# Will this change to a Trainium2 kernel pass its check?

The kernel runs 3 model parts in a row (switch, bloom560, glmedge) on the 8 cores of one Trainium2 chip. It is written with Tile and Bass and kept as a source tree under src/, which a build step joins into one file. The check builds it, runs it in the instruction-level simulator with the race detector on, and compares the outputs with a reference. The source before the change passes.

## The change

~~~diff
--- a/src/bloom560/load.py
+++ b/src/bloom560/load.py
@@ -6,9 +6,9 @@
         st.load(a.wraw2, a.wraw2[:, i, :, :], w[0:768, :].rearrange("(p k) c -> p k c", p=128))
         st.load(a.wext2, a.wext2[0:42, i, :, :], w[768:1020, :].rearrange("(p k) c -> p k c", p=42))
         st.load(a.wext2, a.wext2[42:43, i, 0:4, :], w[1020:1024, :].rearrange("(p k) c -> p k c", p=1))
-def load_out_projection(k, halves):
+def load_out_projection(k):
     w = k.ins["bloom560_w_o"][:, :].rearrange("(k p) c -> p k c", p=128)
-    for h in halves:
+    for h in range(2):
         k.stream.load(k.a.wo2, k.a.wo2[:, 4 * h : 4 * h + 4, :], w[:, 4 * h : 4 * h + 4, :])
 def load_up(k, chunks):
     w = k.ins["bloom560_w_up"][:, :].rearrange("(p k) f -> p k f", p=128)
--- a/src/bloom560/plan.py
+++ b/src/bloom560/plan.py
@@ -17,7 +17,7 @@
     **stack(A0 + 38_944, ("y1b", [1024], BF), ("brow2", [2, 1024], BF), end=A0 + 45_088),
     **stack(
         A0 + 47_136,
-        ("colv", [64], F32), ("ba2", [6], BF), ("bx2", [6], BF), ("negm2", [16], F32), ("rec2", [8], F32), ("bias2", [4], F32), ("st2", [4, 6], F32), ("mv2", [2], F32), ("shift2", [1], F32), end=A0 + 48_160,
+        ("colv", [70], F32), ("ba2", [6], BF), ("bx2", [6], BF), ("negm2", [16], F32), ("rec2", [8], F32), ("bias2", [4], F32), ("st2", [4, 6], F32), ("mv2", [2], F32), ("shift2", [1], F32), end=A0 + 48_160,
     ),
 }
 
--- a/src/bloom560/prepare.py
+++ b/src/bloom560/prepare.py
@@ -4,7 +4,6 @@
 from src.common.kernel import ACTF, ALU
 def zero(k):
     a, g = k.a, k.nc.gpsimd
-    g.memset(a.six[:, 1024:], 0.0)
     return k.pool(g.memset(a.wext2[:, :, 4:6, :], 0.0))
 def pad(k):
     a, v = k.a, k.nc.vector
--- a/src/bloom560/sections.py
+++ b/src/bloom560/sections.py
@@ -32,10 +32,11 @@
         biases = prepare.biases(k)
         warm(k, 3, 14)
         rest(k, "z2t")
+        load.load_up(k, (6,))
         k.dve.wait(k.nc.sync, biases)
         load.load_up(k, (2, 7))
         load.load_row_biases(k)
-        load.load_down(k, range(5))
+        load.load_down(k, range(4))
         attention.attention(k, biases)
 def feed(k):
     nc = k.nc
@@ -47,7 +48,7 @@
     ):
         touch(k, pe="wo2 wu2_0 wu2_3 wu2_6 wu2_2 wu2_7 wd2_0 wd2_1", act="hid2", dve="z3 h3t")
         rest(k, "mix2")
-        late = load.load_down(k, range(5, 8))
+        late = load.load_down(k, range(4, 8))
         outproj.begin(k)
         warm(k, 2, 4)
         ticks = outproj.project(k)
--- a/src/common/columns.py
+++ b/src/common/columns.py
@@ -1,44 +1,46 @@
 from src.common.arena import BF
-SIXES, EIGHTS = ("bloom560_g_a", "bloom560_b_a", "switch_g_m"), ("bloom560_g_m", "bloom560_b_m", "glmedge_g_m", "glmedge_g_m")
-EXT, EIGHT, SLOPE = 18, 30, 62
+from src.common.stream import bunch
+SIXES, EIGHTS = ("bloom560_g_a", "bloom560_b_a", "switch_g_m", "switch_g_a"), ("bloom560_g_m", "bloom560_b_m", "glmedge_g_m", "glmedge_g_m")
+EXT, EIGHT, SLOPE = 24, 36, 68
 QUADS, ROWS = "bloom560_b_up", ("bloom560_b_q", "bloom560_b_k", "bloom560_b_v")
 AT = {QUADS: 0} | {name: 32 + i for i, name in enumerate(ROWS)}
 NT = 32 + len(ROWS)
-def load_gain(k):
-    return k.stream.load(k.a.garow, k.a.garow[0:1, :], k.ins["switch_g_a"][:].unsqueeze(0))
-def turn_gain(k, out):
-    for i in range(6):
-        last = k.nc.tensor.matmul(out[:, i : i + 1], k.a.garow[0:1, i::6], k.a.ident[0:1, 0:1], start=True, stop=True)
-    return k.pe(last)
-def load_rows(k):
-    a, st, ins, got = k.a, k.stream, k.ins, []
-    for i, name in enumerate(SIXES):
-        vec = ins[name][:]
-        got.append(st.load(a.six, a.six[i : i + 1, 0 : vec.shape[0]], vec.unsqueeze(0)))
-    for i, name in enumerate(EIGHTS[:2]):
-        got.append(st.load(a.eight, a.eight[i : i + 1, :], ins[name][:].unsqueeze(0)))
+def load_sixes(k):
+    vec = {name: k.ins[name][:] for name in SIXES}
+    return bunch(k, [(k.a.six, k.a.six[i : i + 1, 0 : vec[name].shape[0]], vec[name].unsqueeze(0)) for i, name in enumerate(SIXES)])
+def load_rest(k):
+    a, st, ins = k.a, k.stream, k.ins
+    got = [st.load(a.eight, a.eight[i : i + 1, :], ins[name][:].unsqueeze(0)) for i, name in enumerate(EIGHTS[:2])]
     got.append(st.load(a.eight, a.eight[2:4, :], ins["glmedge_g_m"][:].rearrange("(h f) -> h f", h=2)))
     got.append(st.load(a.sloperow, a.sloperow[0:1, :], ins["bloom560_slope"][:].unsqueeze(0)))
     for i, name in enumerate(ROWS):
         st.load(a.vrows, a.vrows[i : i + 1, :], ins[name][:].unsqueeze(0))
     st.load(a.vquads, a.vquads[0:8, :], ins[QUADS][:].rearrange("(c f) -> c f", c=8))
     return got
-def columns(k, out):
-    a, nc, v, ident = k.a, k.nc, k.nc.vector, k.a.ident
-    put = lambda at, rows, x, m=128: nc.tensor.matmul(out[0:m, at : at + rows], x, ident[0:rows, 0:rows], start=True, stop=True)
+def put(k, out, at, rows, x, m=128):
+    return k.nc.tensor.matmul(out[0:m, at : at + rows], x, k.a.ident[0:rows, 0:rows], start=True, stop=True)
+def turn_sixes(k, out):
+    a, v = k.a, k.nc.vector
     for i in range(6):
-        put(3 * i, 3, a.six[0:3, i:768:6])
-        put(EXT + 2 * i, 2, a.six[0:2, 768 + i : 768 + i + 6 * 42 + 1 : 6], 43)
+        last = put(k, out, 4 * i, 4, a.six[0:4, i:768:6])
+    k.pe.wait(v, k.pe(last))
+    return k.dve(v.tensor_copy(a.colv[:, 0:EXT], out[:, 0:EXT]))
+def turn_rest(k, out):
+    a = k.a
+    for i in range(6):
+        put(k, out, EXT + 2 * i, 2, a.six[0:2, 768 + i : 768 + i + 6 * 42 + 1 : 6], 43)
     for i in range(8):
-        put(EIGHT + 4 * i, 4, a.eight[0:4, i::8])
-    k.pe.wait(v, k.pe(nc.tensor.matmul(out[:, SLOPE : SLOPE + 2], a.ones[0:1, :], a.sloperow[0:1, :], start=True, stop=True)))
-    v.tensor_copy(a.colv[:, 0:EXT], out[:, 0:EXT])
+        put(k, out, EIGHT + 4 * i, 4, a.eight[0:4, i::8])
+    return k.pe(k.nc.tensor.matmul(out[:, SLOPE : SLOPE + 2], a.ones[0:1, :], a.sloperow[0:1, :], start=True, stop=True))
+def copy_rest(k, out, tick):
+    a, v = k.a, k.nc.vector
+    k.pe.wait(v, tick)
     v.tensor_copy(a.colv[0:43, EXT:EIGHT], out[0:43, EXT:EIGHT])
-    v.tensor_copy(a.ba2[:], out[:, 1:EXT:3])
     v.tensor_copy(a.bx2[0:43, :], out[0:43, EXT + 1 : EIGHT : 2])
+    v.tensor_copy(a.ba2[:], a.colv[:, 1:EXT:4])
     return k.dve(v.tensor_copy(a.colv[:, EIGHT:], out[:, EIGHT : SLOPE + 2]))
 def six(a, name, i):
-    at = 3 * i + SIXES.index(name)
+    at = 4 * i + SIXES.index(name)
     return a.colv[:, at : at + 1]
 def ext(a, name, i):
     at = EXT + 2 * i + SIXES.index(name)
--- a/src/common/constants.py
+++ b/src/common/constants.py
@@ -5,7 +5,7 @@
     C0,
     ("vrows", [128], BF), ("vquads", [512], BF),
     ("cols", [NT], F32),
-    ("ga1f", [6], F32), ("index", [1], I32), ("sloperow", [2], BF),
+    ("index", [1], I32), ("sloperow", [2], BF),
     ("ident", [128], BF),
     ("flip", [128], BF),
     ("below", [128], BF),
@@ -22,6 +22,8 @@
     a, g, pool = k.a, k.nc.gpsimd, k.pool
     numbers(k, pool(g.iota(a.counti[:, 252:253], pattern=[[0, 1]], base=0, channel_multiplier=1)))
     g.memset(a.zeros[:], 0.0)
+    g.memset(a.six[:, 1024:], 0.0)
+    g.memset(a.ones[:], 1.0)
     g.memset(a.side[:], 1.0)
     pool.wait(g, pool(g.memset(a.ident[:], 0.0)))
     ramp(k, a.ident[:], 1.0, ALU.not_equal, [[-1, 128]])
@@ -37,10 +39,9 @@
     dve(v.tensor_copy(a.row16[:, 0:2], a.counti[:, 253:255]))
 def build(k):
     a, g, pool = k.a, k.nc.gpsimd, k.pool
-    for tile in (a.flip, a.below, a.blocks):
-        g.memset(tile[:], 0.0)
-    early = pool(g.memset(a.ones[:], 1.0))
-    pool.wait(g, early)
+    g.memset(a.flip[:], 0.0)
+    g.memset(a.below[:], 0.0)
+    pool.wait(g, pool(g.memset(a.blocks[:], 0.0)))
     ramp(k, a.flip[:], 1.0, ALU.not_equal, [[1, 128]], base=-127)
     ramp(k, a.below[:], 1.0, ALU.is_ge, [[-1, 128]])
     ramp(k, a.blocks[:], 0.0625, ALU.is_ge, [[-16, 8], [0, 16]])
--- a/src/common/kernel.py
+++ b/src/common/kernel.py
@@ -10,6 +10,7 @@
         self.tc, self.nc, self.ins, self.outs, self.a = tc, tc.nc, ins, outs, arena
         nc = self.nc
         self.stream = Stream(tc)
+        self.bunch = tc.alloc_semaphore("bunch")
         self.pool, self.pe = Counter(tc, "pool", nc.gpsimd), Counter(tc, "pe", nc.tensor)
         self.act, self.dve = Counter(tc, "act", nc.scalar), Counter(tc, "dve", nc.vector)
     def load_index(self):
--- a/src/common/stream.py
+++ b/src/common/stream.py
@@ -16,6 +16,12 @@
         self.counts[i] += 16
         self.done.setdefault((sem, self.counts[i]), []).append(tensor[:])
         return sem, self.counts[i]
+def bunch(k, loads):
+    for _, out, in_ in loads:
+        k.nc.scalar.dma_start(out=out, in_=in_).then_inc(k.bunch, 16)
+    ticket = k.bunch, 16 * len(loads)
+    k.stream.done.setdefault(ticket, []).extend(tensor[:] for tensor, _, _ in loads)
+    return ticket
 def landed(engine, *tickets):
     for sem, count in tickets:
         engine.wait_ge(sem, count)
--- a/src/schedule.py
+++ b/src/schedule.py
@@ -25,11 +25,10 @@
         exchange(k, [(a.got2[:], a.mix2[:])], rearrange=HEADS)
         y0.send()
         bloom.feed(k)
-        on_rank0(k, y0.store)
         exchange(k, [(a.x4n[:], a.z4[1:32:2, :])], repeat="R j f -> S (R j) f")
         y1.send()
         glm.feed(k)
-        on_rank0(k, lambda: (y1.own(), y1.store()))
+        on_rank0(k, lambda: (y0.store(), y1.own(), y1.store()))
         parts = [(a.parts3_0[:], a.part3_0[:]), (a.parts3_1[:], a.part3_1[:])]
         exchange(k, parts, lambda: (glm.finish(k), y2.own()), y2.moves(), rearrange="R (S j) f -> S (R j) f", sizes=dict(j=16))
         on_rank0(k, y2.store)
--- a/src/switch/attention.py
+++ b/src/switch/attention.py
@@ -4,8 +4,9 @@
 class Attention(Units):
     units = [(0, i, 1024) for i in range(8)] + [(1, i, 1024) for i in range(4)]
     on_dve = (1, 3, 5, 7, 9)
-    def __init__(self, k, tokens, ones, ready):
+    def __init__(self, k, tokens, ones, ready, late):
         super().__init__(k)
+        self.late = late
         a = k.a
         self.key, self.v = a.k1, a.v1
         self.s, self.p, self.pt, self.nat, self.negm, self.rec, self.back = a.s1, a.p1, a.pt1, a.nat1, a.negm1, a.rec1, a.flip
@@ -32,6 +33,10 @@
         if u == 0:
             self.k.act.wait(self.k.nc.tensor, self.v1)
         super().mix(u)
+    def send(self, first, n, on_act=False):
+        for engine, tick in zip((self.k.nc.tensor, self.k.nc.vector, self.k.nc.scalar), (*self.late, self.late[1])):
+            self.k.pool.wait(engine, tick)
+        super().send(first, n, on_act)
     def q(self, head, tile):
         return (self.k.a.qb1 if head else self.k.a.qa1)[:, 128 * tile : 128 * tile + 128]
     def bias(self, head, tile, n):
--- a/src/switch/front.py
+++ b/src/switch/front.py
@@ -1,24 +1,28 @@
 from src.common.arena import BF
+from src.common.columns import six
 from src.common.kernel import ACTF
 from src.common.norm import mean_square
 from src.switch.config import D, EPS, KT
 TURNED = (0, 4, 5)
-def load_x(k, n):
-    x = k.ins["switch_x"][512 * n : 512 * n + 512, :].rearrange("(p i) f -> p i f", i=4)
-    return dict.fromkeys(range(4 * n, 4 * n + 4), k.stream.load(k.a.x1all, k.a.x1all[:, 4 * n : 4 * n + 4, :], x))
+ON_ACT = (1, 3, 4, 5)
+def load_x(k, first, n):
+    half, i = first // 4, first % 4
+    x = k.ins["switch_x"][512 * half : 512 * half + 512, :].rearrange("(p i) f -> p i f", i=4)
+    return dict.fromkeys(range(first, first + n), k.stream.load(k.a.x1all, k.a.x1all[:, first : first + n, :], x[:, i : i + n, :]))
 class Tokens:
     def __init__(self, k, got):
-        self.k, self.got, self.ticks = k, got, {}
+        self.k, self.got, self.ticks, self.squared = k, got, {}, {}
     def wait(self, engine, *key):
         counter, tick = self.ticks[key]
         counter.wait(engine, tick)
     def square(self, i):
         nc, a = self.k.nc, self.k.a
-        eng, c, junk = (nc.scalar, self.k.act, a.junk_s) if i % 2 else (nc.vector, self.k.dve, a.junk_v)
+        eng, c, junk = (nc.scalar, self.k.act, a.junk_s) if i in ON_ACT else (nc.vector, self.k.dve, a.junk_v)
         eng.wait_ge(*self.got[i])
-        if i >= 2:
-            self.wait(eng, "square", i - 2)
-        self.ticks["square", i] = c, c(mean_square(nc, eng, junk[:], a.x1all[:, i, :], D, a.r1[:, i : i + 1]))
+        if eng in self.squared:
+            c.wait(eng, self.squared[eng])
+        self.squared[eng] = c(mean_square(nc, eng, junk[:], a.x1all[:, i, :], D, a.r1[:, i : i + 1]))
+        self.ticks["square", i] = c, self.squared[eng]
     def rstd(self, j):
         a, s, act = self.k.a, self.k.nc.scalar, self.k.act
         r = a.r1[:, 2 * j : 2 * j + 2]
@@ -47,6 +51,6 @@
         eng, counter = (nc.scalar, self.k.act) if b == 1 else (nc.vector, self.k.dve)
         self.wait(eng, "turned", n, b)
         for c in (2 * b, 2 * b + 1):
-            out, in_, g = a.h1t[:, c, 512 * n : 512 * n + 512], a.bank(TURNED[b], dtype=BF)[:, 512 * (c % 2) :][:, 0:512], a.ga1f[:, c : c + 1]
+            out, in_, g = a.h1t[:, c, 512 * n : 512 * n + 512], a.bank(TURNED[b], dtype=BF)[:, 512 * (c % 2) :][:, 0:512], six(a, "switch_g_a", c)
             self.ticks["out", n, c] = counter, counter(eng.activation(out, in_, ACTF.Copy, scale=g) if b == 1 else eng.tensor_scalar_mul(out, in_, g))
 
--- a/src/switch/plan.py
+++ b/src/switch/plan.py
@@ -19,7 +19,6 @@
         ("sent_in", [2, 768], BF), ("back_in", [2, 768], BF),
     ),
     **stack(WU2 + 21_504, ("junk_v", [768], BF), ("junk_s", [768], BF)),
-    **stack(WU2 + 16_384, ("garow", [768], BF)),
     **stack(
         A0,
         ("h1", [768], BF), ("sent", [2, 768], BF), ("hc", [6, SLOTS], BF), ("hid1", [12, 192], BF), ("eo", [2, 768], BF),
--- a/src/switch/sections.py
+++ b/src/switch/sections.py
@@ -4,27 +4,27 @@
 from src.common import columns, constants
 from src.common.norm import LN_EXP
 from src.common.order import finished, section
-from src.common.stream import rest, resume
+from src.common.stream import landed, rest, resume
 from src.common.warm import touch, warm
 from src.switch import attention, experts, front, load, outproj, qkv, route
 def attend(k):
     nc, a = k.nc, k.a
     with section(
         k, "switch_attention",
-        pe="ps ident zeros garow x1all h1t w_raw qa1 qb1 k1 p1 pt1 v1 nat1 flip",
-        act="ps x1all junk_s r1 ga1f h1t qf1 k1 v1 s1 negm1 p1 pt1 mix1",
-        dve="ps counti row16 ga1f x1all junk_v r1 h1t side k1 qf1 qa1 qb1 bias_a bias_b s1 negm1 pt1 rec1 nat1 mix1",
+        pe="ps ident zeros ones six eight sloperow x1all h1t w_raw qa1 qb1 k1 p1 pt1 v1 nat1 flip",
+        act="ps x1all junk_s r1 colv h1t qf1 k1 v1 s1 negm1 p1 pt1 mix1",
+        dve="ps counti row16 colv ba2 bx2 x1all junk_v r1 h1t side k1 qf1 qa1 qb1 bias_a bias_b s1 negm1 pt1 rec1 nat1 mix1",
         pool=constants.ALL + " w_raw six wext2 v1 mix1",
     ):
+        got_s = columns.load_sixes(k)
         nc.scalar.preload_act_table_set(LN_EXP)
         first = constants.begin(k)
         k.pool.wait(nc.tensor, first)
-        warm(k, 3, 10)
+        warm(k, 3, 8)
         got_i = k.load_index()
-        got_x = front.load_x(k, 0)
-        got_g = columns.load_gain(k)
-        got_x |= front.load_x(k, 1)
+        got_x = front.load_x(k, 0, 2) | front.load_x(k, 2, 2) | front.load_x(k, 4, 4)
         got_w = qkv.load_w(k)
+        got_r = columns.load_rest(k)
         k.pid, k.pid_sp = k.find(nc.vector, got_i), k.find(nc.sync, got_i)
         k.half, k.half_s, k.half_sp = k.pid % 2, k.find(nc.scalar, got_i) % 2, k.pid_sp % 2
         got_w = qkv.own_first(k, got_w, k.find(nc.gpsimd, got_i) % 2)
@@ -33,10 +33,9 @@
             x.square(i)
             if i % 2:
                 x.rstd(i // 2)
-        nc.tensor.wait_ge(*got_g)
-        k.pe.wait(nc.vector, columns.turn_gain(k, a.bank(1)))
-        gain = k.dve(nc.vector.tensor_copy(a.ga1f[:], a.bank(1)[:, 0:6]))
-        k.dve.wait(nc.scalar, gain)
+        nc.tensor.wait_ge(*got_s)
+        gain = columns.turn_sixes(k, a.bank(1))
+        warm(k, 3, 3)
         for i in range(4):
             x.scale(i)
             if i % 2:
@@ -46,20 +45,20 @@
         load.load_own_tokens(k)
         route.load_gates(k)
         load.load_expert(k, "gate")
-        got_v = columns.load_rows(k)
         load.load_expert(k, "up")
         x.square(4)
-        k.dve.wait(nc.vector, gain)
+        x.square(6)
+        for engine in (nc.scalar, nc.vector):
+            k.dve.wait(engine, gain)
+        landed(nc.tensor, *got_r)
+        rest_turned = columns.turn_rest(k, a.bank(1))
         x.out(0, 1)
-        x.square(5)
-        x.rstd(2)
         x.out(0, 0)
         x.out(0, 2)
         k.pool.wait(nc.tensor, got_w[qkv.K])
         first_k = qkv.project(k, qkv.K, 0, x)
-        k.pool.wait(nc.tensor, got_w[qkv.Q])
-        first_q = qkv.project(k, qkv.Q, 0, x)
-        x.square(6)
+        x.square(5)
+        x.rstd(2)
         x.square(7)
         x.rstd(3)
         for i in range(4, 8):
@@ -71,26 +70,24 @@
         late = constants.build(k)
         zeros = k.pool(nc.gpsimd.memset(a.mix1[:], 0.0))
         bloom_load.load_qkv(k, prepare.zero(k))
-        bloom_load.load_up(k, (0,))
+        k.pool.wait(nc.tensor, got_w[qkv.Q])
+        first_q = qkv.project(k, qkv.Q, 0, x)
         keys = [qkv.keys(k, 0, first_k, on_act=True)]
+        columns.copy_rest(k, a.bank(1), rest_turned)
         for b in range(3):
             x.out(1, b)
-        k.pool.wait(nc.tensor, got_w[qkv.V])
-        keys[0][0].wait(nc.tensor, keys[0][1])
-        qkv.project_v(k, 0, x, range(2))
         second_k = qkv.project(k, qkv.K, 1, x)
         queries = qkv.queries(k, 0, first_q, on_act=True)
         k.pool.wait(nc.vector, first)
         own = qkv.own(k, 0, queries)
-        first_v = qkv.project_v(k, 0, x, range(2, 4))
+        k.pool.wait(nc.tensor, got_w[qkv.V])
+        keys[0][0].wait(nc.tensor, keys[0][1])
+        first_v = qkv.project_v(k, 0, x, range(4))
         keys.append(qkv.keys(k, 1, second_k, on_act=True))
         first_v = qkv.values(k, 0, first_v, ones)
         for ticket in got_b:
             nc.vector.wait_ge(*ticket)
-        k.pool.wait(nc.vector, zeros)
-        k.pool.wait(nc.scalar, zeros)
-        k.pool.wait(nc.tensor, late)
-        attention.Attention(k, x, ones, {0: [*keys, (k.dve, own)], 1: [(k.act, first_v)]}).run()
+        attention.Attention(k, x, ones, {0: [*keys, (k.dve, own)], 1: [(k.act, first_v)]}, (late, zeros)).run()
 def dispatch(k):
     a = k.a
     with section(
@@ -100,8 +97,7 @@
         dve="ps gown mown rank sel pos16 selg gall mall sums mine owner split nrow nrowb cnt row16 val compact count comb expand h1 rr",
     ):
         rest(k, "mix1")
-        bloom_load.load_up(k, (1,))
-        bloom_load.load_out_projection(k, (0,))
+        bloom_load.load_up(k, (0, 1))
         route.masks(k)
         route.sender(k)
         outproj.begin(k)
@@ -118,22 +114,17 @@
     nc, a = k.nc, k.a
     with section(
         k, "switch_experts",
-        pe="ps six eight sloperow ones ident sent_in compact hc w_e_gate w_e_up hid1 w_e_down expand eo zeros",
+        pe="ps sent_in compact hc w_e_gate w_e_up hid1 w_e_down expand eo zeros",
         act="ps zeros colv hc relu1 eo back wraw2 wqkv2",
-        dve="ps colv ba2 bx2 cnt ncmax flag hc relu1 hid1 eo back alibi2 wqkv2 wext2",
+        dve="ps colv cnt ncmax flag hc relu1 hid1 eo back alibi2 wqkv2 wext2",
         pool="hid1 alibi2",
     ):
         touch(k, pe="compact", act="hc relu1", dve="hid1", spare=5)
-        columned = columns.columns(k, a.bank(7))
         warm(k, 6, 2)
-        for engine in (nc.scalar, nc.vector, nc.tensor):
-            k.dve.wait(engine, columned)
         tail = k.pool(nc.gpsimd.memset(a.hid1[:, :, experts.SLOTS :], 0.0))
         got_down = load.load_expert(k, "down")
-        bloom_load.load_out_projection(k, (1,))
-        bloom_load.load_up(k, (3, 4))
-        k.pe.wait(nc.sync, k.pe.n)
-        bloom_load.load_up(k, (5, 6))
+        bloom_load.load_out_projection(k)
+        bloom_load.load_up(k, (3, 4, 5))
         ready = experts.compaction(k)
         aside = chain(prepare.alongside(k), route.overflow(k))
         hid = experts.gate_up(k, ready, aside)
~~~

## Review

The diff removes garow from src/switch/plan.py and widens colv from 64 to 70 in src/bloom560/plan.py, and it loads six before anything else. This look starts from the garow hunk: at which offsets do the tiles of the switch plan lie, and does the file place six, junk_s or colv's neighbours?

~~~text
$ cat -n src/switch/plan.py | sed -n '1,50p'
1	from src.common.arena import A0, BF, F32, I32, WD2, WU2, stack
2	from src.switch.config import SLOTS
3	E0 = WD2
4	N0 = WU2 + 37_376
5	PLAN = {
6	    **stack(E0, ("w_e_gate", [6, 1536], BF), ("w_e_up", [6, 1536], BF), ("w_e_down", [12, 768], BF), end=WU2),
7	    **stack(N0, ("w_raw", [3, 6, 192], BF), ("six", [1032], BF), ("eight", [1024], BF), end=N0 + 11_520),
8	    **stack(N0 + 11_520, ("wo1", [8, 768], BF), end=WU2 + 65_536),
9	    **stack(WU2 + 28_672, ("xo", [768], BF)),
10	    **stack(WU2 + 30_720, ("bias_a", [1920], BF), ("bias_b", [1408], BF), end=N0),
11	    **stack(A0, ("x1all", [8, 768], BF), ("h1t", [6, 1024], BF)),
12	    **stack(A0, ("s1", [2, 1024], F32), ("p1", [2, 1024], BF), ("nat1", [4, 64], BF)),
13	    **stack(WU2 + 24_576, ("pt1", [2, 1024], BF)),
14	    **stack(A0 + 45_088, ("qf1", [1024], BF), end=A0 + 48_160),
15	    **stack(A0 + 24_576, ("qa1", [1024], BF), ("k1", [1024], BF), ("v1", [8, 2, 65], BF), ("qb1", [512], BF), ("mix1", [8, 128], BF), ("got1", [8, 128], BF)),
16	    **stack(
17	        A0 + 35_872,
18	        ("sel", [2, 128], BF), ("comb", [2, 128], BF), ("compact", [2, 256], BF), ("expand", [2, 2, 128], BF),
19	        ("sent_in", [2, 768], BF), ("back_in", [2, 768], BF),
20	    ),
21	    **stack(WU2 + 21_504, ("junk_v", [768], BF), ("junk_s", [768], BF)),
22	    **stack(WU2 + 16_384, ("garow", [768], BF)),
23	    **stack(
24	        A0,
25	        ("h1", [768], BF), ("sent", [2, 768], BF), ("hc", [6, SLOTS], BF), ("hid1", [12, 192], BF), ("eo", [2, 768], BF),
26	        ("back", [2, 768], BF), ("relu1", [2, SLOTS], F32), end=A0 + 22_016,
27	    ),
28	    **stack(
29	        A0 + 48_160,
30	        ("r1", [8], F32), ("negm1", [12], F32), ("rec1", [4], F32), ("rr", [2], F32), end=A0 + 48_640,
31	    ),
32	}
33	FALLBACK = stack(
34	    A0 + 18_912,
35	    ("ft", [6, 128], BF), ("facc", [768], F32), ("fw", [2, 6, 128], BF), ("fd", [768], BF), ("frelu", [128], F32),
36	    ("fhid", [128], BF), ("fgate", [1], F32), ("fterm", [2, 768], BF), end=A0 + 35_872,
37	)
38	ROUTE = stack(
39	    WU2 + 61_184,
40	    ("count", [256], F32),
41	    ("pos16", [2, 16], F32),
42	    ("row16", [2], F32),
43	    ("counti", [256], I32),
44	    ("gown", [8], BF), ("gall", [8, 8], BF), ("mown", [8], BF), ("mall", [8, 8], BF), ("sums", [8], F32), ("mine", [8], BF), ("owner", [8, 16], BF), ("split", [8, 8], BF),
45	    ("rank", [8], F32), ("val", [2, 2], F32), ("nrow", [2], F32), ("nrowb", [2], BF), ("cnt", [64], F32), ("selg", [2, 128], BF), ("ncmax", [12], F32), ("flag", [2], I32), end=WU2 + 65_536,
46	)
~~~

The lines place six right after w_raw at N0 = WU2 + 37_376 and do not name colv; qf1 of 1024 BF starts at A0 + 45_088 and so ends at A0 + 47_136, where the hunk of src/bloom560/plan.py starts colv's stack. Which tiles does that plan put there, and which bytes do wu2, wo2 and wd2 take, whose loads the diff moves?

~~~text
$ cat -n src/bloom560/plan.py | sed -n '1,40p'
1	from src.common.arena import A0, BF, F32, W0, WD2, WO2, WQ2, WU2, stack
2	PLAN = {
3	    **{f"wd2_{c}": (WD2 + 8192 * c, [4, 1024], BF) for c in range(8)},
4	    **{f"wu2_{c}": (WU2 + 8192 * c, [4096], BF) for c in range(8)},
5	    **stack(WO2, ("wo2", [8, 1024], BF)),
6	    **stack(WQ2, ("wraw2", [3, 6, 128], BF), ("wqkv2", [6, 3, 128], BF), end=A0),
7	    **stack(WU2 + 16_384, ("wext2", [3, 6, 128], BF), end=WU2 + 21_504),
8	    **stack(W0 + 40_960, ("s2", [2, 1024], F32), ("p2", [2, 1024], BF), ("pt2", [2, 1024], BF), end=W0 + 57_344),
9	    **stack(W0 + 57_344, ("alibi2", [2, 1024], F32), end=WU2),
10	    **stack(
11	        A0,
12	        ("y0b", [768], BF), ("z2", [768], BF), ("z2t", [2, 6, 64], BF), ("qa2", [1024], BF), ("qb2", [1024], BF), ("k2", [1024], BF),
13	        ("vt2", [1024], BF), ("v2", [8, 2, 65], BF), ("nat2", [4, 64], BF), end=A0 + 22_016,
14	    ),
15	    **stack(A0 + 22_016, ("zall2_0", [8, 6, 64], BF), ("zall2_1", [8, 6, 64], BF), ("mix2", [8, 128], BF), ("got2", [8, 128], BF)),
16	    **stack(A0 + 22_016, ("hid2", [32, 128], BF), ("h3t", [8, 128], BF), ("z3", [1024], BF)),
17	    **stack(A0 + 38_944, ("y1b", [1024], BF), ("brow2", [2, 1024], BF), end=A0 + 45_088),
18	    **stack(
19	        A0 + 47_136,
20	        ("colv", [64], F32), ("ba2", [6], BF), ("bx2", [6], BF), ("negm2", [16], F32), ("rec2", [8], F32), ("bias2", [4], F32), ("st2", [4, 6], F32), ("mv2", [2], F32), ("shift2", [1], F32), end=A0 + 48_160,
21	    ),
22	}
~~~

The lines put wu2_5 at WU2 + 40_960 to 49_152, over six, eight and the first 256 bytes of wo1 (WU2 + 48_896), wext2 at garow's old WU2 + 16_384, and s2 in W0. The diff drops the sync wait before load_up (5, 6). Where are wo1, wu2_, six and colv named over src/?

~~~text
$ grep -rnE '\bwo1\b|wu2_|\bsix\b|\bcolv\b|a\.wu2|load_up|load_out_projection|load_down|columns\.|def rest|def section' src
src/bloom560/sections.py:36:        load.load_up(k, (2, 7))
src/bloom560/sections.py:38:        load.load_down(k, range(5))
src/bloom560/sections.py:46:        dve="w3u colv",
src/bloom560/sections.py:48:        touch(k, pe="wo2 wu2_0 wu2_3 wu2_6 wu2_2 wu2_7 wd2_0 wd2_1", act="hid2", dve="z3 h3t")
src/bloom560/sections.py:50:        late = load.load_down(k, range(5, 8))
src/bloom560/sections.py:60:        finished(k, k.pe, *(f"wu2_{i}" for i in range(8)))
src/bloom560/sections.py:62:        glm_load.load_down(k)
src/bloom560/mlp.py:16:                w = getattr(a, f"wu2_{t}")
src/bloom560/plan.py:4:    **{f"wu2_{c}": (WU2 + 8192 * c, [4096], BF) for c in range(8)},
src/bloom560/plan.py:20:        ("colv", [64], F32), ("ba2", [6], BF), ("bx2", [6], BF), ("negm2", [16], F32), ("rec2", [8], F32), ("bias2", [4], F32), ("st2", [4, 6], F32), ("mv2", [2], F32), ("shift2", [1], F32), end=A0 + 48_160,
src/bloom560/prepare.py:7:    g.memset(a.six[:, 1024:], 0.0)
src/bloom560/prepare.py:19:    dve.wait(v, dve(v.tensor_scalar_mul(a.alibi2[:, 0, :], ints, columns.slope(a, 0))))
src/bloom560/prepare.py:21:    scaled = dve(v.tensor_scalar_mul(a.alibi2[:, 1, :], ints, columns.slope(a, 1)))
src/bloom560/prepare.py:33:            dve(v.scalar_tensor_tensor(out, a.wext2[0:43, :, t - 1, :], columns.ext(a, "bloom560_g_a", t - 1), out, op0=ALU.mult, op1=ALU.add))
src/bloom560/prepare.py:35:            scaled = act(s.activation(a.wqkv2[:, t, :, :], a.wraw2[:, :, t, :], ACTF.Copy, scale=columns.six(a, "bloom560_g_a", t)))
src/bloom560/prepare.py:39:    pe.wait(v, pe(columns.turn(k, a.bank(7))))
src/bloom560/prepare.py:40:    cols = dve(v.tensor_copy(a.cols[:], a.bank(7).bitcast(BF)[:, 0 : columns.NT]))
src/bloom560/prepare.py:51:    at = columns.AT["bloom560_b_q"]
src/bloom560/load.py:9:def load_out_projection(k, halves):
src/bloom560/load.py:13:def load_up(k, chunks):
src/bloom560/load.py:16:        tile = getattr(k.a, f"wu2_{c}")
src/bloom560/load.py:18:def load_down(k, chunks):
src/switch/experts.py:1:from src.common.columns import six
src/switch/experts.py:16:            scale = six(a, "switch_g_m", t)
src/switch/fallback.py:3:from src.common.columns import six
src/switch/fallback.py:13:        nc.vector.tensor_scalar_mul(a.ft[:, t, :], turned[:, 128 * t : 128 * t + 128], six(a, "switch_g_m", t))
src/switch/sections.py:17:        pool=constants.ALL + " w_raw six wext2 v1 mix1",
src/switch/sections.py:25:        got_g = columns.load_gain(k)
src/switch/sections.py:37:        k.pe.wait(nc.vector, columns.turn_gain(k, a.bank(1)))
src/switch/sections.py:45:        load.load_out_projection(k)
src/switch/sections.py:49:        got_v = columns.load_rows(k)
src/switch/sections.py:74:        bloom_load.load_up(k, (0,))
src/switch/sections.py:98:        pe="ps ident selg compact xo got1 wo1 sel h1 zeros below mown owner mine ones split blocks nrowb",
src/switch/sections.py:103:        bloom_load.load_up(k, (1,))
src/switch/sections.py:104:        bloom_load.load_out_projection(k, (0,))
src/switch/sections.py:108:        touch(k, pe="wo1", act="sent", dve="h1", bank=6, spare=5)
src/switch/sections.py:121:        pe="ps six eight sloperow ones ident sent_in compact hc w_e_gate w_e_up hid1 w_e_down expand eo zeros",
src/switch/sections.py:122:        act="ps zeros colv hc relu1 eo back wraw2 wqkv2",
src/switch/sections.py:123:        dve="ps colv ba2 bx2 cnt ncmax flag hc relu1 hid1 eo back alibi2 wqkv2 wext2",
src/switch/sections.py:127:        columned = columns.columns(k, a.bank(7))
(64 lines in all)
~~~

The diff imports bunch in src/common/columns.py, and landed beside rest and resume in src/switch/sections.py, from src/common/stream.py; the sections come from src/common/order.py. This look starts from that import: how does a section order a load into bytes that another tile held before, and what does finished add?

~~~text
$ cat -n src/common/order.py | sed -n '1,60p'
1	from contextlib import contextmanager
2	class Counter:
3	    def __init__(self, tc, name, engine):
4	        self.sem, self.engine, self.n = tc.alloc_semaphore(name), engine, 0
5	        self.seen = {}
6	    def __call__(self, ins, by=1):
7	        ins.then_inc(self.sem, by)
8	        self.n += by
9	        return self.n
10	    def wait(self, engine, tick):
11	        if tick > self.seen.get(engine, 0):
12	            engine.wait_ge(self.sem, tick)
13	            self.seen[engine] = tick
14	    def reset(self):
15	        self.n, self.seen = 0, {}
16	def finished(k, counter, *names):
17	    k.early.setdefault((counter.sem, counter.n), []).extend(getattr(k.a, x)[:] for x in names)
18	@contextmanager
19	def section(k, name, **uses):
20	    counters = dict(pe=k.pe, act=k.act, dve=k.dve, pool=k.pool)
21	    for c in counters.values():
22	        c.reset()
23	    k.stream.reset()
24	    k.early, done = {}, {}
25	    with k.tc.tile_critical(name=name, done=done):
26	        yield
27	        for which, names in uses.items():
28	            c = counters[which]
29	            assert c.n, (name, which)
30	            done.setdefault((c.sem, c.n), []).extend(getattr(k.a, x)[:] for x in names.split())
31	        for key, tensors in (*k.early.items(), *k.stream.done.items()):
32	            done.setdefault(key, []).extend(tensors)
~~~

src/common/order.py line 25 opens each section as tile_critical with done ticks per tile, and line 31 adds the stream's done tickets; finished adds early ticks. The bunch hunk adds its ticket to that table. From the hunk in src/common/stream.py: which queue and which semaphore does each load take, how may counts mix, and what do rest and landed do?

~~~text
$ cat -n src/common/stream.py | sed -n '1,60p'
1	RING = 8
2	class Stream:
3	    def __init__(self, tc):
4	        self.queue = tc.nc.sync
5	        self.ring = [tc.alloc_semaphore(f"load{i}") for i in range(RING)]
6	        self.next, self.counts, self.done = 0, [0] * RING, {}
7	    def reset(self):
8	        self.counts, self.done = [0] * RING, {}
9	    def load(self, tensor, out, in_):
10	        i = self.next
11	        self.next = (i + 1) % RING
12	        sem = self.ring[i]
13	        if self.counts[i]:
14	            self.queue.wait_ge(sem, self.counts[i])
15	        self.queue.dma_start(out=out, in_=in_).then_inc(sem, 16)
16	        self.counts[i] += 16
17	        self.done.setdefault((sem, self.counts[i]), []).append(tensor[:])
18	        return sem, self.counts[i]
19	def landed(engine, *tickets):
20	    for sem, count in tickets:
21	        engine.wait_ge(sem, count)
22	def rest(k, name):
23	    k.stream.load(getattr(k.a, name), k.a.first_column(name)[0:1, :], k.ins["bloom560_b_o"][0:1].unsqueeze(0))
24	def resume(k):
25	    k.act.wait(k.stream.queue, k.act.n)
26	    k.dve.wait(k.stream.queue, k.dve.n)
~~~

Lines 1-18 show a ring of eight semaphores on sync, with a wait before each reuse within a section, so tickets of load do not mix; rest loads one value the same way. The hunk in src/bloom560/sections.py moves wd2_4 from the attention section into the feed section's late. Which instruction waits for late there, and does it cover wd2_4, and what stands ahead of load_up (6,)?

~~~text
$ cat -n src/bloom560/sections.py | sed -n '12,70p'
12	    with section(
13	        k, "bloom_norm",
14	        pe="ps comb back_in ident z2 zeros",
15	        act="ps zeros y0b mv2 z2t",
16	        dve="ps y0b st2 mv2 z2",
17	    ):
18	        touch(k, pe="comb", act="z2t", dve="y0b z2")
19	        k.act.wait(k.nc.scalar, k.act(k.nc.scalar.activation(k.a.y0b[:, 767:768], k.a.zeros[:, 0:1], ACTF.Copy)))
20	        front.norm(k, *combine.combine(k))
21	        finished(k, k.dve, "z2t")
22	def attend(k):
23	    with section(
24	        k, "bloom_attention",
25	        pe="ps ident vrows vquads wraw2 ba2 wext2 bx2 wqkv2 zall2_0 zall2_1 vt2 qa2 qb2 k2 p2 pt2 v2 nat2 zeros",
26	        act="ps zeros bias2 qa2 vt2 v2 s2 negm2 p2 pt2 mix2",
27	        dve="ps cols bias2 qa2 qb2 k2 v2 alibi2 negm2 s2 pt2 rec2 nat2 mix2",
28	        pool="strip3",
29	    ):
30	        glm_front.constants(k)
31	        touch(k, pe="wqkv2", act="qa2 vt2 v2 p2", dve="k2 qb2 s2 mix2")
32	        biases = prepare.biases(k)
33	        warm(k, 3, 14)
34	        rest(k, "z2t")
35	        k.dve.wait(k.nc.sync, biases)
36	        load.load_up(k, (2, 7))
37	        load.load_row_biases(k)
38	        load.load_down(k, range(5))
39	        attention.attention(k, biases)
40	def feed(k):
41	    nc = k.nc
42	    with section(
43	        k, "bloom_mlp",
44	        pe="ps zeros ones brow2 ident y0b got2 wo2 z3 h3t hid2 y1b " + " ".join(f"wd2_{i}" for i in range(8)),
45	        act="ps zeros mv2 shift2 z3 h3t hid2 cols r3 gate3",
46	        dve="w3u colv",
47	    ):
48	        touch(k, pe="wo2 wu2_0 wu2_3 wu2_6 wu2_2 wu2_7 wd2_0 wd2_1", act="hid2", dve="z3 h3t")
49	        rest(k, "mix2")
50	        late = load.load_down(k, range(5, 8))
51	        outproj.begin(k)
52	        warm(k, 2, 4)
53	        ticks = outproj.project(k)
54	        k.pe.wait(nc.sync, ticks[-1])
55	        loaded = glm_load.load_gate_up(k)
56	        ready = outproj.norm(k, ticks)
57	        glm_front.own_rows(k)
58	        finished(k, k.dve, "own3")
59	        gelu = mlp.up(k, ready)
60	        finished(k, k.pe, *(f"wu2_{i}" for i in range(8)))
61	        k.pe.wait(nc.sync, k.pe.n)
62	        glm_load.load_down(k)
63	        nc.scalar.preload_act_table_set(LN_EXP)
64	        fold = glm_mlp.Fold(k, loaded)
65	        fold.multiply("gate")
66	        finished(k, k.act, "w3g")
67	        fold.multiply("up")
68	        finished(k, k.act, "w3u")
69	        fold.add("gate", range(8))
70	        done = mlp.down(k, gelu, late)
~~~

Line 70 gives late to mlp.down after mlp.up, and lines 35-36 show load_up (2, 7) behind a wait for biases; the waits that mlp.down makes were not in those lines. The grep named src/bloom560/mlp.py:16 for wu2. In that file, does down index late by chunk with a fixed offset such as five, or wait for the whole list?

~~~text
$ cat -n src/bloom560/mlp.py | sed -n '1,60p'
1	from src.bloom560.config import FT, KT
2	from src.bloom560.outproj import HALVES, row_bias
3	from src.common.columns import turned
4	from src.common.kernel import ACTF
5	def up(k, ready):
6	    nc, a, pe, act, s = k.nc, k.a, k.pe, k.act, k.nc.scalar
7	    ticks = []
8	    for g in range(FT // 4):
9	        bank = a.bank(3 + g % 4)
10	        if g >= 4:
11	            act.wait(nc.tensor, ticks[g - 4])
12	        for m in range(4 * g, 4 * g + 4):
13	            for t in range(KT):
14	                if g == 0:
15	                    ready[t][0].wait(nc.tensor, ready[t][1])
16	                w = getattr(a, f"wu2_{t}")
17	                last = nc.tensor.matmul(bank[:, 128 * (m % 4) : 128 * (m % 4) + 128], w[:, 512 * g + m % 4 : 512 * g + 512 : 4], a.h3t[:, t, :], start=t == 0, stop=t == KT - 1)
18	        pe.wait(s, pe(last))
19	        for m in range(4 * g, 4 * g + 4):
20	            last = s.activation(a.hid2[:, m, :], bank[:, 128 * (m % 4) : 128 * (m % 4) + 128], ACTF.Gelu_apprx_tanh, bias=turned(a, "bloom560_b_up", 8 * (m % 4) + g))
21	        ticks.append(act(last))
22	    return ticks
23	def down(k, ticks, late):
24	    nc, a = k.nc, k.a
25	    done = []
26	    for lo, hi in HALVES:
27	        row_bias(k, 1, lo)
28	        for m in range(FT):
29	            k.act.wait(nc.tensor, ticks[m // 4])
30	            if lo == 0 and m % 4 == 0 and m // 4 in late:
31	                nc.tensor.wait_ge(*late[m // 4])
32	            w = getattr(a, f"wd2_{m // 4}")
33	            last = nc.tensor.matmul(a.ps[:, lo:hi], a.hid2[:, m, :], w[:, m % 4, lo:hi], start=False, stop=m == FT - 1, skip_group_check=True)
34	        done.append(k.pe(last))
35	    return done
~~~

Lines 30-31 look late up by chunk, m // 4, before the first half reads it, so wd2_4 is covered if load_down keys by chunk (likely, not read). From the hunk in src/schedule.py, which moves y0.store behind glm.feed: where are store, own, send and y0's tile defined, and which tiles share its memory?

~~~text
$ grep -rnE '\by0\b|y0b|def (store|own|send|moves|on_rank0|exchange)|\.store\(|"y[0-9]|\by1\b|y_all|class .*(Out|Gather|Result)' src
src/bloom560/sections.py:15:        act="ps zeros y0b mv2 z2t",
src/bloom560/sections.py:16:        dve="ps y0b st2 mv2 z2",
src/bloom560/sections.py:18:        touch(k, pe="comb", act="z2t", dve="y0b z2")
src/bloom560/sections.py:19:        k.act.wait(k.nc.scalar, k.act(k.nc.scalar.activation(k.a.y0b[:, 767:768], k.a.zeros[:, 0:1], ACTF.Copy)))
src/bloom560/sections.py:44:        pe="ps zeros ones brow2 ident y0b got2 wo2 z3 h3t hid2 y1b " + " ".join(f"wd2_{i}" for i in range(8)),
src/bloom560/front.py:12:    three = act(s.copy(a.y0b[:, 512:768], a.ps[:, 512:768]))
src/bloom560/front.py:14:    rounded = act(s.copy(a.y0b[:, 0:512], a.ps[:, 0:512]))
src/bloom560/front.py:18:    dve.wait(v, dve(v.bn_stats(out=a.st2[:, 2, :], in_=a.y0b[:, 512:768])))
src/bloom560/front.py:23:    dve.wait(nc.tensor, dve(v.tensor_scalar(a.z2[:], a.y0b[:], a.mv2[:, 0:1], a.mv2[:, 1:2], op0=ALU.subtract, op1=ALU.mult)))
src/bloom560/plan.py:12:        ("y0b", [768], BF), ("z2", [768], BF), ("z2t", [2, 6, 64], BF), ("qa2", [1024], BF), ("qb2", [1024], BF), ("k2", [1024], BF),
src/bloom560/plan.py:17:    **stack(A0 + 38_944, ("y1b", [1024], BF), ("brow2", [2, 1024], BF), end=A0 + 45_088),
src/bloom560/outproj.py:14:        nc.tensor.matmul(a.ps[:, lo:hi], a.ident[:], a.y0b[:, at : at + hi - lo], start=False, stop=False, skip_group_check=True)
src/switch/route.py:21:def sender(k):
src/switch/qkv.py:13:def own_first(k, got, half):
src/switch/qkv.py:37:def own(k, n, ready):
src/schedule.py:9:    y0, y1 = Rows(k, a.y0b, k.outs[0]), Rows(k, a.y1b, k.outs[1])
src/schedule.py:24:        y0.own()
src/schedule.py:26:        y0.send()
src/schedule.py:28:        on_rank0(k, y0.store)
src/schedule.py:30:        y1.send()
src/schedule.py:32:        on_rank0(k, lambda: (y1.own(), y1.store()))
src/common/exchange.py:5:def exchange(k, parts, then=None, moves=(), **pattern):
src/common/exchange.py:16:def on_rank0(k, work):
src/common/exchange.py:23:def send_to_rank0(k, cc, moves, sems, barrier=False):
src/common/exchange.py:42:    def own(self):
src/common/exchange.py:44:    def send(self):
src/common/exchange.py:46:    def store(self):
src/common/exchange.py:53:    def own(self):
src/common/exchange.py:56:    def moves(self):
src/common/exchange.py:59:    def store(self):
src/common/softmax.py:94:    def send(self, first, n, on_act=False):
src/glmedge/sections.py:21:        touch(k, pe="same16", dve="y2_0", spare=4)
src/glmedge/sections.py:24:        finished(k, k.act, "y2_0")
src/glmedge/sections.py:25:        finished(k, k.dve, "y2_0")
src/glmedge/front.py:11:def own_rows(k):
src/glmedge/front.py:18:    finished(k, dve, "y1b")
src/glmedge/front.py:27:    finished(k, dve, "y1b")
src/glmedge/plan.py:7:    **stack(WU2 + 24_576, ("y2all_0", [1024], BF), ("y2all_1", [1024], BF), ("y2_0", [1024], BF), ("y2_1", [1024], BF)),
~~~

The grep shows y0 = Rows(k, a.y0b, k.outs[0]) at src/schedule.py:9, and own, send and store in src/common/exchange.py:42-59; y0b lies at the start of A0 (src/bloom560/plan.py:11-12, printed above). Which memory does store read: y0b in SBUF, which glm.feed may overwrite, or a buffer of its own, and what orders store after the senders?

~~~text
$ cat -n src/common/exchange.py | sed -n '1,64p'
1	from concourse import mybir
2	from concourse.replica_groups import get_cc_xor_peer_info
3	from src.common.arena import BF
4	from src.common.kernel import CORES
5	def exchange(k, parts, then=None, moves=(), **pattern):
6	    n, sent = len(parts), k.nc.gpsimd.remote_dma_broadcast_local_sem_inc * len(parts)
7	    outs = [out for out, _ in parts] + [every for _, every, _ in moves]
8	    with k.tc.collective(replica_groups=CORES, shared_outs=outs, sems=n + 1 + len(moves)) as cc:
9	        for (out, in_), sem in zip(parts, cc.sems):
10	            inc = cc.remote_dma_broadcast_einops(out, in_, remote_sem=sem, local_sem=cc.sems[n], **pattern)
11	            cc.wait_inc(sem, inc, acquire=[out])
12	        cc.wait_inc(cc.sems[n], sent, acquire_for_writing=[in_ for _, in_ in parts], block_collective=True)
13	        if then:
14	            then()
15	            send_to_rank0(k, cc, moves, cc.sems[n + 1 :])
16	def on_rank0(k, work):
17	    for arm in k.tc.SwitchCoreId([mybir.EngineType.SP], n=128):
18	        if arm.logical % 8 == 0:
19	            work()
20	def to_rank0(k, moves):
21	    with k.tc.collective(replica_groups=CORES, shared_outs=[every for _, every, _ in moves], sems=len(moves), stream=moves[0][0].tensor.name) as cc:
22	        send_to_rank0(k, cc, moves, cc.sems, barrier=True)
23	def send_to_rank0(k, cc, moves, sems, barrier=False):
24	    for arm in k.tc.SwitchCoreId([mybir.EngineType.Pool], n=128):
25	        rank = arm.logical % 8
26	        if rank:
27	            peer = get_cc_xor_peer_info(arm.logical, rank, node_id_4=arm.node_id_4)
28	            route = dict(pid=peer.peer_pid, routing_id=peer.peer_routing_id, dma_engine_mask=peer.peer_dma_mask)
29	            for (part, _, place), sem in zip(moves, sems):
30	                cc.remote_dma(place(rank), part, remote_sem=sem, **route)
31	            continue
32	        if barrier:
33	            cc.wait_entry_barrier(synchronizes=[])
34	        masks = [get_cc_xor_peer_info(arm.logical ^ r, r, node_id_4=arm.node_id_4).peer_dma_mask for r in range(1, 8)]
35	        for (_, every, _), sem in zip(moves, sems):
36	            cc.wait_inc(sem, sum(mask.bit_count() for mask in masks), acquire=[every])
37	class Rows:
38	    def __init__(self, k, tile, out):
39	        self.k, self.tile = k, tile
40	        self.every = k.nc.dram_tensor(f"{tile.name}_all", [8, 128, tile.shape[1]], BF)
41	        self.rows = out[:, :].rearrange("(b r j) f -> b r j f", b=4, r=8)
42	    def own(self):
43	        self.k.nc.sync.dma_start(out=self.rows[:, 0, :, :], in_=self.tile[:])
44	    def send(self):
45	        to_rank0(self.k, [(self.tile[:], self.every[:, :, :], lambda rank: self.every[rank, :, :])])
46	    def store(self):
47	        pieces = lambda rows: rows.rearrange("r j f -> r (j f)").rearrange("r (c e) -> c r e", e=2048)
48	        for b in range(4):
49	            self.k.nc.sync.dma_start(out=pieces(self.rows[b, 1:, :, :]), in_=pieces(self.every[1:, 32 * b : 32 * b + 32, :]))
50	class Blocks:
51	    def __init__(self, k, tiles, out):
52	        self.k, self.tiles, self.out = k, tiles, out
53	    def own(self):
54	        for tile, _, cols in self.tiles:
55	            self.k.nc.scalar.dma_start(out=self.out[0:16, cols], in_=tile[0:16, :])
56	    def moves(self):
57	        place = lambda every: lambda rank: every[16 * rank : 16 * rank + 16, :]
58	        return [(tile[0:16, :], every[:, :], place(every)) for tile, every, _ in self.tiles]
59	    def store(self):
60	        for _, every, cols in self.tiles:
61	            self.k.nc.sync.dma_start(out=self.out[16:, cols], in_=every[16:, :])
~~~

Lines 46-49 show store copying from every, a DRAM tensor made at line 40, so y0.store reads no part of y0b and a later store keeps its source. The grep put send at src/common/softmax.py:94, which the diff overrides with the waits for late and zeros. Which engine reads flip, the self.back of Attention, or writes mix1 before send is called?

~~~text
$ cat -n src/common/softmax.py | sed -n '36,112p'
36	            last = nc.tensor.matmul(out[:, x : min(n, x + 512)], self.q(head, tile), self.key[:, x : min(n, x + 512)], start=True, stop=True)
37	        self.t["score", u] = k.pe, k.pe(last)
38	    def maximum(self, u):
39	        k, v, (head, tile, n) = self.k, self.k.nc.vector, self.units[u]
40	        self.wait(v, "score", u)
41	        if u >= 2:
42	            self.wait(v, "exp", u - 2, 0)
43	        self.t["max", u] = k.dve, k.dve(v.tensor_tensor_reduce(
44	            out=self.s[:, u % 2, 0:n], in0=k.a.bank(2 * (u % 2), 2)[:, 0:n], in1=self.bias(head, tile, n), scale=-1.0, scalar=3.0e38,
45	            op0=ALU.add, op1=ALU.min, accum_out=self.negm[:, u : u + 1],
46	        ))
47	    def exp(self, u):
48	        k, s = self.k, self.k.nc.scalar
49	        self.wait(s, "max", u)
50	        if u >= 2:
51	            self.wait(s, "turn", u - 2, 0)
52	        for i, lo, hi, _ in self.halves(u):
53	            x = slice(128 * lo, 128 * hi)
54	            self.t["exp", u, i] = k.act, k.act(s.activation(self.p[:, u % 2, x], self.s[:, u % 2, x], ACTF.Exp, bias=self.negm[:, u : u + 1], scale=-1.0))
55	    def turn(self, u, only=slice(None)):
56	        k, nc = self.k, self.k.nc
57	        for i, lo, hi, bank in self.halves(u)[only]:
58	            self.wait(nc.tensor, "exp", u, i)
59	            if u >= 2:
60	                self.wait(nc.tensor, *(("max", u - 1) if i else ("copy", u - 2, 0)))
61	            for j in range(lo, hi):
62	                last = nc.tensor.transpose(k.a.bank(bank, dtype=BF)[:, 128 * (j - lo) : 128 * (j - lo) + 128], self.weights(self.p[:, u % 2, :], j), k.a.ident[:])
63	            self.t["turn", u, i] = k.pe, k.pe(last)
64	    def copy(self, u):
65	        k, nc = self.k, self.k.nc
66	        on_dve = u in self.on_dve or u == self.last
67	        eng, c, copy = (nc.vector, k.dve, nc.vector.tensor_copy) if on_dve else (nc.scalar, k.act, nc.scalar.copy)
68	        for i, lo, hi, bank in self.halves(u):
69	            self.wait(eng, "turn", u, i)
70	            if u >= 2 and not i:
71	                self.wait(eng, "mix", u - 2)
72	            self.t["copy", u, i] = c, c(copy(self.pt[:, u % 2, 128 * lo : 128 * hi], k.a.bank(bank, dtype=BF)[:, 0 : 128 * (hi - lo)]))
73	    def mix(self, u):
74	        k, nc, (bank, place), taken = self.k, self.k.nc, self.mixed(u), COLUMNS[self.units[u][0]]
75	        if u % 4 == 0 and u >= 8:
76	            self.wait(nc.tensor, "sent", u - 8)
77	        if u == self.last:
78	            self.wait(nc.tensor, "sent", u - 7)
79	        out, v, n = k.a.bank(bank)[:, 128 * place : 128 * place + 65], self.v[:].rearrange("p j h e -> p j (h e)"), self.units[u][2] // 128
80	        for i, lo, hi, _ in self.halves(u):
81	            self.wait(nc.tensor, "copy", u, i)
82	            for j in range(lo, hi):
83	                last = nc.tensor.matmul(out, self.pt[:, u % 2, 128 * j : 128 * j + 128], v[:, j, taken], start=j == 0, stop=j == n - 1)
84	        self.t["mix", u] = k.pe, k.pe(last)
85	    def places(self, first, n):
86	        lo = min(self.mixed(u)[1] for u in range(first, first + n))
87	        return slice(lo, lo + n)
88	    def normalize(self, first, n):
89	        k, v, at = self.k, self.k.nc.vector, self.places(first, n)
90	        out = k.a.bank(self.mixed(first)[0]).rearrange("p (u e) -> p u e", u=4)[:, at, :]
91	        self.wait(v, "mix", first + n - 1)
92	        k.dve.wait(v, k.dve(v.reciprocal(self.rec[:, at], out[:, :, 64])))
93	        self.t["nat", first] = k.dve, k.dve(v.tensor_tensor(self.nat[:, at, :], out[:, :, 0:64], self.rec[:, at].unsqueeze(2).broadcast_to([128, n, 64]), op=ALU.mult))
94	    def send(self, first, n, on_act=False):
95	        k, nc, at, head = self.k, self.k.nc, self.places(first, n), self.units[first][0]
96	        self.wait(nc.tensor, "nat", first)
97	        turned = k.a.bank(self.mixed(first)[0], dtype=BF)[0:64, 0:512]
98	        for u in range(at.start, at.stop):
99	            last = nc.tensor.transpose(turned[:, 128 * u : 128 * u + 128], self.nat[:, u, :], self.back[:])
100	        eng, c = (nc.scalar, k.act) if on_act else (nc.vector, k.dve)
101	        k.pe.wait(eng, k.pe(last))
102	        for out, in_ in self.sent(first // 4, at.start, n, turned[:, 128 * at.start : 128 * at.stop], on_act):
103	            last = self.deliver(eng, head, out, in_, on_act)
104	        self.t["sent", first] = c, c(last)
105	    def deliver(self, eng, head, out, in_, on_act):
106	        return eng.copy(out, in_) if on_act else eng.tensor_copy(out, in_)
107	    def run(self, beside):
108	        n = self.last + 1
109	        for step in range(n):
110	            at = lambda place: beside[step, place]() if (step, place) in beside else None
111	            self.score(step)
112	            self.maximum(step)
~~~

Line 99 reads back (flip) and lines 102-103 write in send, on scalar or vector, so the moved waits stand ahead of both; score and maximum use banks 0 to 3 (lines 36-45). The diff now keeps bank 1 from turn_rest until copy_rest, with first_k and first_q between. The grep named src/switch/qkv.py: which banks do project, project_v and queries take, and with which waits?

~~~text
$ cat -n src/switch/qkv.py | sed -n '1,78p'
1	import concourse.bass as bass
2	from src.common.kernel import ACTF
3	from src.switch.config import KT
4	Q, K, V = range(3)
5	def natural(half):
6	    return half.rearrange("p (i t q) -> p t q i", i=4, q=32)
7	def tiles(half, back=False):
8	    x = half.rearrange("p (t u) -> p t u", t=4)
9	    return (x[:, :, ::-1] if back else x).rearrange("p t (q i) -> p t q i", i=4)
10	def load_w(k):
11	    a, ins = k.a, k.ins
12	    return {m: k.stream.load(a.w_raw, a.w_raw[:, m, :, :], ins[f"switch_w_{'qkv'[m]}"][:, :].rearrange("(p k) c -> p k c", p=128)) for m in (K, Q, V)}
13	def own_first(k, got, half):
14	    g, w, ticks = k.nc.gpsimd, k.a.w_raw, {}
15	    for m in (K, Q, V):
16	        g.wait_ge(*got[m])
17	        ticks[m] = k.pool(g.tensor_copy(w[:, m, :, 0:64], w[:, m, :, bass.ds(half * 128, 64)]))
18	    return ticks
19	def heads(k, m, t):
20	    return k.a.w_raw[:, m, t, 0:128]
21	def project(k, m, n, tokens):
22	    nc, a = k.nc, k.a
23	    for t in range(KT):
24	        tokens.wait(nc.tensor, "out", n, t)
25	        last = nc.tensor.matmul(a.bank({Q: 6, K: 2}[m] + n), heads(k, m, t), a.h1t[:, t, 512 * n : 512 * n + 512], start=t == 0, stop=t == KT - 1)
26	    return k.pe(last)
27	def keys(k, n, projected, on_act):
28	    nc, out, in_ = k.nc, tiles(k.a.k1[:, 512 * n : 512 * n + 512]), natural(k.a.bank(2 + n))
29	    eng, c, copy = (nc.scalar, k.act, nc.scalar.copy) if on_act else (nc.vector, k.dve, nc.vector.tensor_copy)
30	    k.pe.wait(eng, projected)
31	    return c, c(copy(out, in_))
32	def queries(k, n, projected, on_act):
33	    nc, out, in_ = k.nc, tiles(k.a.qf1[:, 512 * n : 512 * n + 512], back=True), natural(k.a.bank(6 + n))
34	    eng, c = (nc.scalar, k.act) if on_act else (nc.vector, k.dve)
35	    k.pe.wait(eng, projected)
36	    return c, c(eng.activation(out, in_, ACTF.Copy, scale=0.125) if on_act else eng.tensor_scalar_mul(out, in_, 0.125))
37	def own(k, n, ready):
38	    cols = slice(512 * n, 512 * n + 512)
39	    ready[0].wait(k.nc.vector, ready[1])
40	    return k.dve(k.nc.vector.tensor_scalar_mul(k.a.qa1[:, cols], k.a.qf1[:, cols], k.a.side[:, 0:1]))
41	def shared(k):
42	    return k.dve(k.nc.vector.tensor_scalar_mul(k.a.qb1[:], k.a.qf1[:, bass.ds(k.half * 512, 512)], k.a.side[:, 1:2]))
43	VALUES = (2, 5)
44	def project_v(k, n, tokens, parts):
45	    nc, a = k.nc, k.a
46	    for i in parts:
47	        at = 512 * n + 128 * i
48	        for t in range(KT):
49	            tokens.wait(nc.tensor, "out", n, t)
50	            last = nc.tensor.matmul(a.bank(VALUES[n])[:, 128 * i : 128 * i + 128], a.h1t[:, t, at : at + 128], heads(k, V, t), start=t == 0, stop=t == KT - 1)
51	    return k.pe(last)
52	def values(k, n, projected, ones):
53	    a, s = k.a, k.nc.scalar
54	    k.pe.wait(s, projected)
55	    k.pool.wait(s, ones)
56	    return k.act(s.copy(a.v1[:, 4 * n : 4 * n + 4, :, 0:64], a.bank(VALUES[n]).rearrange("p (i h c) -> p i h c", i=4, h=2)))
~~~

Line 25 puts Q in bank 6 and K in bank 2 plus n, and lines 43-50 put V in 2 and 5, so bank 1 is untouched by them; V over bank 2 still follows the wait for keys[0]. The hunk in src/switch/front.py makes squares 6 and 7 both vector work and 4 and 5 both scalar work. Does rstd wait for both squares of its pair, and what do scale and turn wait for?

~~~text
$ cat -n src/switch/front.py | sed -n '8,52p'
8	    return dict.fromkeys(range(4 * n, 4 * n + 4), k.stream.load(k.a.x1all, k.a.x1all[:, 4 * n : 4 * n + 4, :], x))
9	class Tokens:
10	    def __init__(self, k, got):
11	        self.k, self.got, self.ticks = k, got, {}
12	    def wait(self, engine, *key):
13	        counter, tick = self.ticks[key]
14	        counter.wait(engine, tick)
15	    def square(self, i):
16	        nc, a = self.k.nc, self.k.a
17	        eng, c, junk = (nc.scalar, self.k.act, a.junk_s) if i % 2 else (nc.vector, self.k.dve, a.junk_v)
18	        eng.wait_ge(*self.got[i])
19	        if i >= 2:
20	            self.wait(eng, "square", i - 2)
21	        self.ticks["square", i] = c, c(mean_square(nc, eng, junk[:], a.x1all[:, i, :], D, a.r1[:, i : i + 1]))
22	    def rstd(self, j):
23	        a, s, act = self.k.a, self.k.nc.scalar, self.k.act
24	        r = a.r1[:, 2 * j : 2 * j + 2]
25	        for i in (2 * j, 2 * j + 1):
26	            self.wait(s, "square", i)
27	        act.wait(s, act(s.activation(r, r, ACTF.Ln, bias=EPS)))
28	        self.ticks["rstd", j] = act, act(s.activation(r, r, ACTF.Exp, scale=-0.5))
29	    def scale(self, i):
30	        x, v = self.k.a.x1all[:, i, :], self.k.nc.vector
31	        self.wait(v, "rstd", i // 2)
32	        self.ticks["scale", i] = self.k.dve, self.k.dve(v.tensor_scalar_mul(x, x, self.k.a.r1[:, i : i + 1]))
33	    def turn(self, j):
34	        a, nc, n = self.k.a, self.k.nc, j // 2
35	        for i in (2 * j, 2 * j + 1):
36	            self.wait(nc.tensor, "scale", i)
37	        for c in range(KT):
38	            if j == 2:
39	                self.wait(nc.tensor, "out", 0, c | 1)
40	            for i in (2 * j, 2 * j + 1):
41	                at = 512 * (c % 2) + 128 * (i % 4)
42	                last = nc.tensor.transpose(a.bank(TURNED[c // 2], dtype=BF)[:, at : at + 128], a.x1all[:, i, c::KT], a.ident[:])
43	            if j % 2 and c % 2:
44	                self.ticks["turned", n, c // 2] = self.k.pe, self.k.pe(last)
45	    def out(self, n, b):
46	        a, nc = self.k.a, self.k.nc
47	        eng, counter = (nc.scalar, self.k.act) if b == 1 else (nc.vector, self.k.dve)
48	        self.wait(eng, "turned", n, b)
49	        for c in (2 * b, 2 * b + 1):
50	            out, in_, g = a.h1t[:, c, 512 * n : 512 * n + 512], a.bank(TURNED[b], dtype=BF)[:, 512 * (c % 2) :][:, 0:512], a.ga1f[:, c : c + 1]
51	            self.ticks["out", n, c] = counter, counter(eng.activation(out, in_, ACTF.Copy, scale=g) if b == 1 else eng.tensor_scalar_mul(out, in_, g))
~~~

Lines 25-26 show that rstd waits for both squares of its pair by key and lines 31 and 36 keep scale and turn behind it, so ON_ACT opens nothing between the squares and rstd, scale or turn. Flip, mix1 and y0 are closed by lines read. Among the points that stay open because their code was not read are the keys of load_down's result, Tile's own waits between sections, and the detector's view of four transfers on bunch. Does the changed kernel pass the check?

## Verdict

1. The change loads and turns six, eight and sloperow in the attention section, moves weight loads between sections, delays the waits for late and zeros, and delays y0.store.
2. Bank 1: formerly columns filled bank 7 in the experts section. project takes bank 6 or 2 plus n, project_v bank 2 or 5 (qkv.py:25, 43-50), turn takes 0, 4, 5. Score takes bank 1 only behind own, a vector tick after copy_rest. Turn waits for scale (front.py:36), a vector tick after the gain copy.
3. Weightiest risk: wu2_5 (WU2 + 40_960 to 49_152) covers six, eight and the start of wo1. Formerly sync waited for the PE reads in the same section. Those reads now end one or more sections earlier, and order.py:25-32 hands Tile their done ticks; Tile's handling was not read, so this is likely closed.
4. bunch: four increments of 16, one ticket of 64, so no subset meets it; the detector's rule was not read.
5. flip and mix1 are used by send (softmax.py:99-103), behind the new waits.
6. Squares 6 and 7 on vector: rstd waits for both (front.py:25-26).
7. wd2_4: mlp.py:30-31 looks late up by chunk, likely keyed so.
8. y0.store reads DRAM every (exchange.py:40, 49), not y0b.
9. colv's six extra columns stay inside the stack by its end; qf1 stops at A0 + 47_136. The most weighty risk likely comes out safe.

Forecast: passes.

## The check

~~~text
tile_stack_switch_bloom560_glmedge.py: 40 modules, 1781 lines
Relative error of output 0 in the simulator: 4.142e-03
Relative error of output 1 in the simulator: 6.884e-03
Relative error of output 2 in the simulator: 8.045e-03
1 passed
~~~

## What the pass rests on

The run ended with 1 passed, so the changed kernel passes; that output names no cause. The diff keeps bank 1 filled by turn_rest on PE until copy_rest reads it on vector, guarded by k.pe.wait(v, tick). Between turn_rest and copy_rest in the attention section of the changed source, does vector wait for any later PE tick that would order this read anyway?

~~~text
$ cat -n src/switch/sections.py | sed -n '28,92p'
28	        k.pid, k.pid_sp = k.find(nc.vector, got_i), k.find(nc.sync, got_i)
29	        k.half, k.half_s, k.half_sp = k.pid % 2, k.find(nc.scalar, got_i) % 2, k.pid_sp % 2
30	        got_w = qkv.own_first(k, got_w, k.find(nc.gpsimd, got_i) % 2)
31	        x = front.Tokens(k, got_x)
32	        for i in range(4):
33	            x.square(i)
34	            if i % 2:
35	                x.rstd(i // 2)
36	        nc.tensor.wait_ge(*got_s)
37	        gain = columns.turn_sixes(k, a.bank(1))
38	        warm(k, 3, 3)
39	        for i in range(4):
40	            x.scale(i)
41	            if i % 2:
42	                x.turn(i // 2)
43	        got_b = load.load_bias(k)
44	        load.load_out_projection(k)
45	        load.load_own_tokens(k)
46	        route.load_gates(k)
47	        load.load_expert(k, "gate")
48	        load.load_expert(k, "up")
49	        x.square(4)
50	        x.square(6)
51	        for engine in (nc.scalar, nc.vector):
52	            k.dve.wait(engine, gain)
53	        landed(nc.tensor, *got_r)
54	        rest_turned = columns.turn_rest(k, a.bank(1))
55	        x.out(0, 1)
56	        x.out(0, 0)
57	        x.out(0, 2)
58	        k.pool.wait(nc.tensor, got_w[qkv.K])
59	        first_k = qkv.project(k, qkv.K, 0, x)
60	        x.square(5)
61	        x.rstd(2)
62	        x.square(7)
63	        x.rstd(3)
64	        for i in range(4, 8):
65	            x.scale(i)
66	            if i % 2:
67	                x.turn(i // 2)
68	        k.dve.wait(nc.gpsimd, k.dve.n)
69	        ones = k.pool(nc.gpsimd.memset(a.v1[:, :, :, 64:65], 1.0))
70	        late = constants.build(k)
71	        zeros = k.pool(nc.gpsimd.memset(a.mix1[:], 0.0))
72	        bloom_load.load_qkv(k, prepare.zero(k))
73	        k.pool.wait(nc.tensor, got_w[qkv.Q])
74	        first_q = qkv.project(k, qkv.Q, 0, x)
75	        keys = [qkv.keys(k, 0, first_k, on_act=True)]
76	        columns.copy_rest(k, a.bank(1), rest_turned)
77	        for b in range(3):
78	            x.out(1, b)
79	        second_k = qkv.project(k, qkv.K, 1, x)
80	        queries = qkv.queries(k, 0, first_q, on_act=True)
81	        k.pool.wait(nc.vector, first)
82	        own = qkv.own(k, 0, queries)
83	        k.pool.wait(nc.tensor, got_w[qkv.V])
84	        keys[0][0].wait(nc.tensor, keys[0][1])
85	        first_v = qkv.project_v(k, 0, x, range(4))
86	        keys.append(qkv.keys(k, 1, second_k, on_act=True))
87	        first_v = qkv.values(k, 0, first_v, ones)
88	        for ticket in got_b:
89	            nc.vector.wait_ge(*ticket)
90	        attention.Attention(k, x, ones, {0: [*keys, (k.dve, own)], 1: [(k.act, first_v)]}, (late, zeros)).run()
91	def dispatch(k):
92	    a = k.a
~~~

Lines 54-76 show no wait of vector on a PE tick at or after turn_rest ahead of copy_rest: out(0, b) waits for turned ticks from before turn_rest, and scale waits for rstd on scalar. The single wait in copy_rest thus stands alone on these lines. Does the kernel fail by race once that wait is taken away and all else stays?

In copy_rest in src/common/columns.py, k.pe.wait(v, tick) makes vector wait until turn_rest has written columns 24 to 69 of bank 1 on PE. The change separates writer and reader (src/switch/sections.py lines 54 and 76) and leaves other work between them. Vector's other waits there on PE or scalar reach PE ticks from before turn_rest, through turned for tokens 0 to 3, or scalar ticks of rstd. Without the wait, the reads of out in copy_rest and the matmuls of turn_rest are unordered, so the race detector should report a race on PSUM, even if the writes come first in simulated time.

~~~diff
--- a/src/common/columns.py
+++ b/src/common/columns.py
@@ -34,7 +34,6 @@
     return k.pe(k.nc.tensor.matmul(out[:, SLOPE : SLOPE + 2], a.ones[0:1, :], a.sloperow[0:1, :], start=True, stop=True))
 def copy_rest(k, out, tick):
     a, v = k.a, k.nc.vector
-    k.pe.wait(v, tick)
     v.tensor_copy(a.colv[0:43, EXT:EIGHT], out[0:43, EXT:EIGHT])
     v.tensor_copy(a.bx2[0:43, :], out[0:43, EXT + 1 : EIGHT : 2])
     v.tensor_copy(a.ba2[:], a.colv[:, 1:EXT:4])
~~~

Data race: the run should stop with RaceCondition in the attention section, between a matmul of turn_rest on PE and a tensor_copy of copy_rest on vector, both in bank 1 of PSUM.

~~~text
tile_stack_switch_bloom560_glmedge.py: 40 modules, 1780 lines
E   concourse.bass_interp.WorkerRaceCondition: Worker process crashed during simulation: 1 (exit code 1), 2 (exit code 1), 3 (exit code 1), 4 (exit code 1), 5 (exit code 1), 6 (exit code 1), 7 (exit code 1), 8 (exit code 1)
E   Worker 1 raised bass_rust.PsumBankConflict: PSUM bank conflict (core 0): DVE READ(ps) and the earlier PE WRITE(ps) both use PSUM bank 1, partitions 0-31, and nothing orders them: the earlier instruction is PE instruction #56 and engine DVE is only synchronized with PE instructions through #41. Two engines may not access one 2048-byte PSUM bank within the same 32-partition quadrant at the same time, reads included and whether or not their bytes overlap (here partitions 0-127 on PE and 0-42 on DVE): the bank is one single-ported RAM per partition and the hardware does not arbitrate. On trn2 the NEFF runs to completion and NRT reports TRAINIUM_NC_ERROR_TYPE_PSUM_COLLISION (NRT_EXEC_COMPLETED_WITH_ERR, code 1004), a colliding read can return corrupted data and a colliding Activation or DVE write is mostly dropped; measured for every pairing of a PE write, an Activation read or write and a DVE read or write in one block, clean across quadrants and across banks. Order the two with a semaphore wait, or put them on different banks. (neuron-cc's scheduler fences such pairs, in a pass conc
E   Prior Instruction I-471 :  PE Matmult out=[dt.float32@ps_set+580:[[4096, 128], [1, 2]]] in=[dt.bfloat16@timed_kernel/sloperow_98_set:[[2, 1], [1, 2]], dt.bfloat16@timed_kernel/ones_103_set:[[128, 1], [1, 128]]] start_tensor_calc=True stop_tensor_calc=True tile_size=(32, 128) tile_position=(0, 0)  update:S[pe]++1 layer=timed_kernel
E   Current Instruction I-601 : DVE TensorCopy out=[dt.float32@timed_kernel/colv_219_set+24:[[70, 43], [1, 12]]] in=[dt.float32@ps_set+536:[[4096, 43], [1, 12]]]  layer=timed_kernel
E   Prior WRITE AP: PhysicalAccessPattern(ap=[[4096, 128], [1, 2]], offset=580, dtype=dt.float32, dynamic_ap_info=None, memref='ps', memsetref='ps_set', shape_register=None, bass_ap=None)
E   Current READ AP: PhysicalAccessPattern(ap=[[4096, 43], [1, 12]], offset=536, dtype=dt.float32, dynamic_ap_info=None, memref='ps', memsetref='ps_set', shape_register=None, bass_ap=None)
E   Prior Instruction Traceback:
E     File "test_sim_stack_switch_bloom560_glmedge.py", line 1161, in test_tile_stack_switch_bloom560_glmedge
E       _rtest()
E     File "test_sim_stack_switch_bloom560_glmedge.py", line 867, in test_tile_stack_switch_bloom560_glmedge
E       _ret = tile_stack_switch_bloom560_glmedge_kernel(tc, ins, outs)
E     File "src/main.py:29, in tile_stack_switch_bloom560_glmedge_kernel
E       schedule__run(k)
E     File "src/schedule.py:12, in schedule__run
E       switch_sections__attend(k)
E     File "src/switch/sections.py:54, in switch_sections__attend
E       rest_turned = common_columns__turn_rest(k, a.bank(1))
E     File "src/common/columns.py:34, in common_columns__turn_rest
E       return k.pe(k.nc.tensor.matmul(out[:, common_columns__SLOPE : common_columns__SLOPE + 2], a.ones[0:1, :], a.sloperow[0:1, :], start=True, stop=True))
E   Current Instruction Traceback:
E     File "test_sim_stack_switch_bloom560_glmedge.py", line 1161, in test_tile_stack_switch_bloom560_glmedge
E       _rtest()
E     File "test_sim_stack_switch_bloom560_glmedge.py", line 867, in test_tile_stack_switch_bloom560_glmedge
E       _ret = tile_stack_switch_bloom560_glmedge_kernel(tc, ins, outs)
E     File "src/main.py:29, in tile_stack_switch_bloom560_glmedge_kernel
E       schedule__run(k)
E     File "src/schedule.py:12, in schedule__run
E       switch_sections__attend(k)
E     File "src/switch/sections.py:76, in switch_sections__attend
E       common_columns__copy_rest(k, a.bank(1), rest_turned)
E     File "src/common/columns.py:37, in common_columns__copy_rest
E       v.tensor_copy(a.colv[0:43, common_columns__EXT:common_columns__EIGHT], out[0:43, common_columns__EXT:common_columns__EIGHT])
E   (The other workers' errors are in this exception's `raised`, and on stderr.)
1 failed
~~~

## Why

In the changed kernel turn_rest writes bank 1 of PSUM on PE (src/switch/sections.py:54), and copy_rest reads it on vector (line 76) behind k.pe.wait(v, tick) on the pe semaphore. With that wait alone removed, the run failed with PsumBankConflict: vector was synchronized with PE only through instruction 41, while the matmul writing columns 68 and 69 was 56; the copy read columns 24 to 35 of the same bank. The runs do not isolate the reuse of six's and eight's bytes by wu2_5, the bunch semaphore, or the moved waits for late and zeros.

In the source before the change and in the version that passed, vector's copies of the columns in src/common/columns.py out of PSUM stood behind a wait for the last matmul that filled them; without that wait, copy_rest's first copy failed.

Read before the verdict: src/switch/plan.py:1-50, src/bloom560/plan.py:1-40, src/common/order.py:1-60, src/common/stream.py:1-60, src/bloom560/sections.py:12-70, src/bloom560/mlp.py:1-60, src/common/exchange.py:1-64, src/common/softmax.py:36-112, src/switch/qkv.py:1-78, src/switch/front.py:8-52.
